# Will this change to a Trainium2 kernel pass its check?

The kernel runs 3 model parts in a row (gemma, jetmoe, whisper) on the 8 cores of one Trainium2 chip. It is written with Tile and Bass and kept as a source tree under src/, which a build step joins into one file. The check builds it, runs it in the instruction-level simulator with the race detector on, and compares the outputs with a reference. The source before the change passes.

## The change

~~~diff
--- a/src/common/ring.py
+++ b/src/common/ring.py
@@ -5,6 +5,7 @@
     first: int
     sources: list
     window: int = None
+    parts: int = 1
     def listed(self):
         return self.ring.holding(self.first, self.first + len(self.sources))
     def load(self, sync):
@@ -12,26 +13,38 @@
         for i, (src, shape) in enumerate(self.sources, self.first):
             if i >= ring.count:
                 sync.wait_ge(ring.freed, i - ring.count + 1)
-            if self.window and i >= self.window:
-                ring.take(sync, i - self.window)
             size = 1
             for extent in shape:
                 size *= extent
             dst = ring.slots[i % ring.count][:, 0:size]
             if len(shape) == 2:
                 dst = dst.rearrange("p (a d) -> p a d", a=shape[0])
-            sync.dma_start(out=dst, in_=src).then_inc(ring.fed[i % ring.count], 16)
+            step = dst.shape[1] // self.parts
+            for at in range(0, dst.shape[1], step):
+                if self.window and len(ring.dues) >= self.window:
+                    sync.wait_ge(*ring.dues[-self.window])
+                sem = ring.due(i)
+                sync.dma_start(out=dst[:, at : at + step], in_=src[:, at : at + step]).then_inc(sem, 16)
 class Ring:
     def __init__(self, sems, count):
         self.count, self.slots = count, []
         self.fed = sems.many("fed", count)
         self.freed = sems.one("freed")
+        self.counts = [0] * count
+        self.dues = []
+        self.complete = {}
     def holding(self, first, end):
         return [self.slots[i % self.count] for i in range(first, min(end, first + self.count))]
-    def feed(self, first, sources, window=None):
-        return Feed(self, first, sources, window)
+    def feed(self, first, sources, window=None, parts=1):
+        return Feed(self, first, sources, window, parts)
+    def due(self, i):
+        n = i % self.count
+        self.counts[n] += 16
+        self.complete[i] = self.fed[n], self.counts[n]
+        self.dues.append(self.complete[i])
+        return self.fed[n]
     def take(self, engine, i):
-        engine.wait_ge(self.fed[i % self.count], 16 * (i // self.count + 1))
+        engine.wait_ge(*self.complete[i])
         return self.slots[i % self.count]
 class Signals:
     def __init__(self):
--- a/src/jetmoe/config.py
+++ b/src/jetmoe/config.py
@@ -27,7 +27,7 @@
 N_PIECES = ND * F // PIECE
 BLOCKS_PER_PIECE = PIECE // P
 RING = 11
-EARLY = 5
+EARLY = 7
 BLOCKS_BEFORE = 11
 GROUPS = ((0, 6), (6, 4), (10, 3), (13, 3))
 N_GROUPS = len(GROUPS)
--- a/src/jetmoe/loads.py
+++ b/src/jetmoe/loads.py
@@ -14,8 +14,8 @@
     k.stream.aside(
         k.nc.scalar, [(k.gates_own[b::TB, :], k.ins["gates"][bass.ds(first + P * b, QOWN), :]) for b in range(TB)]
     )
-def load_ring(k, first, end, after=None, window=None):
-    k.stream.section(f"ring{first}", [k.ring.feed(first, k.pieces[first:end], window)], after=after)
+def load_ring(k, first, end, **how):
+    k.stream.section(f"ring{first}", [k.ring.feed(first, k.pieces[first:end], **how)])
 def keep_own_rows(k):
     for _, rank in k.net.topology.arms(POOL):
         for b in range(TB):
--- a/src/jetmoe/order.py
+++ b/src/jetmoe/order.py
@@ -102,6 +102,7 @@
     k.arrivals.append(send_rows(k, LAST))
     for i in range(LAST):
         collect(k, i)
+def last_sums(k):
     sum_batch(k, LAST)
     collect(k, LAST)
 def end(k):
--- a/src/schedule.py
+++ b/src/schedule.py
@@ -1,6 +1,6 @@
 from src.common.handover import in_place, to_everyone
 from src.common.order import Warm, look_back
-from src.gemma.config import NG, NT
+from src.gemma.config import NT
 from src.gemma.order_attention import attention_half
 from src.gemma.down import output_columns, store as store_gemma
 from src.gemma.plan import place_output
@@ -9,8 +9,8 @@
 from src.jetmoe.config import D as D_JETMOE, EARLY, LAST, OWN, RING, TB, batch_columns
 from src.jetmoe.loads import load_gates, load_ring, weight_pieces
 from src.jetmoe.order import (
-    begin_start, end, fall_back, first_part, fourth_part, gather, last_rows, last_tiles, load_counts, projections, rows,
-    second_part, shared_tile, third_part, turn_half,
+    begin_start, end, fall_back, first_part, fourth_part, gather, last_rows, last_sums, last_tiles, load_counts,
+    projections, rows, second_part, shared_tile, third_part, turn_half,
 )
 from src.jetmoe.plan import add_slots, place_gates, place_last_bank, place_ring
 from src.whisper.config import D as D_WHISPER
@@ -19,29 +19,30 @@
     background, before_x, cross_half, first_norm, first_residual, mlp_half as whisper_mlp, queries, self_attention,
 )
 from src.whisper.plan import open_exchange, place_first, place_late, place_middle, place_small, place_x
-def early_pieces(j, end):
+def early_pieces(j, end, window=1):
     first = len(j.ring.slots)
     add_slots(j, end)
-    load_ring(j, first, end, window=2)
+    load_ring(j, first, end, window=window, parts=4)
 def gemma(g, j):
     attention_half(g)
     place_gates(j)
     load_gates(j)
     first_units(g)
     other_units(g, 1)
+    j.pieces = weight_pieces(j.ins)
+    place_ring(j)
+    early_pieces(j, 2)
     other_units(g, 2)
 def gemma_to_jetmoe(g, j):
     place_output(g)
     j.x = in_place(g.out_all, D_JETMOE)
-    j.pieces = weight_pieces(j.ins)
-    place_ring(j)
-    look_back(g.nc, [g.hid[NT - 1, NG - 1]])
     early_pieces(j, 3)
     down_tile(g, 0)
     first_part(j)
-    early_pieces(j, EARLY)
+    early_pieces(j, 5, window=8)
     down_tile(g, 1)
     second_part(j)
+    early_pieces(j, EARLY)
     down_tile(g, 2)
     third_part(j)
     down_tile(g, 3, lambda: fourth_part(j))
@@ -94,13 +95,15 @@
     last_rows(j)
     place_middle(w)
     background(w)
-    end(j)
 def whisper(j, w):
+    def expert_layer_end():
+        last_sums(j)
+        end(j)
+        place_late(w)
     open_exchange(w)
     place_small(w)
-    place_late(w)
     first_norm(w)
-    self_attention(w)
+    self_attention(w, expert_layer_end)
     first_residual(w)
     store(j, 0)
     queries(w)
--- a/src/whisper/order.py
+++ b/src/whisper/order.py
@@ -40,7 +40,7 @@
     evacuate_qk(k)
     swap_c(k)
     project_qkv(k, 2)
-def self_attention(k):
+def self_attention(k, meanwhile):
     run = k.bg.run
     self_transposes(k)
     run("T00 T01")
@@ -55,6 +55,7 @@
     k.warm(1, 0)
     self_mix_o(k)
     gather_mix_o(k)
+    meanwhile()
     run("K00b")
     self_transposes_c(k)
     run("T10")
~~~

## Review

The diff changes place_ring's position, the ring's semaphore counts, and the order of end, last_sums and place_late. Where are place_ring and place_late defined and called across src, and which other code calls take, feed, freed or holding on the ring?

~~~text
$ grep -rnE 'place_ring|add_slots|place_late|load_ring|early_pieces|\.feed\(|ring\.take|\.freed|\.holding\(|ring\.slots|last_sums|place_last_bank|\bEARLY\b|\.listed\(|look_back' src
src/jetmoe/down.py:31:        piece = k.ring.take(k.nc.tensor, 2 * N_PIECES + n)
src/jetmoe/down.py:40:            p.signal(mm, *(sems + [p.freed] * ((a, c) == order[-1])))
src/jetmoe/down.py:72:    slots = k.ring.holding(2 * N_PIECES, 2 * N_PIECES + len(DOWN))
src/jetmoe/down.py:99:        k.nc.gpsimd.wait_ge(p.freed, SEND_BEHIND)
src/jetmoe/config.py:30:EARLY = 5
src/jetmoe/plan.py:31:def place_ring(k):
src/jetmoe/plan.py:33:def add_slots(k, end):
src/jetmoe/plan.py:34:    for n in range(len(k.ring.slots), end):
src/jetmoe/plan.py:35:        k.ring.slots.append(k.map.tile(f"slot{n}", f"slot{n}", [P, PIECE]))
src/jetmoe/plan.py:47:def place_last_bank(k):
src/jetmoe/routed.py:15:        self.freed = k.ring.freed
src/jetmoe/routed.py:69:    slots = k.ring.holding(0, N_PIECES)
src/jetmoe/routed.py:81:    slots = k.ring.holding(N_PIECES, 2 * N_PIECES)
src/jetmoe/loads.py:17:def load_ring(k, first, end, after=None, window=None):
src/jetmoe/loads.py:18:    k.stream.section(f"ring{first}", [k.ring.feed(first, k.pieces[first:end], window)], after=after)
src/whisper/order.py:1:from src.common.order import Background, look_back
src/whisper/order.py:147:    look_back(k.nc, [k.x_landing, *k.w_qkv, *k.w_ck, *k.mem[:4], k.w_oO, k.w_oC, k.rowsB, k.rowsO, k.b_up])
src/whisper/plan.py:65:def place_late(k):
src/schedule.py:2:from src.common.order import Warm, look_back
src/schedule.py:9:from src.jetmoe.config import D as D_JETMOE, EARLY, LAST, OWN, RING, TB, batch_columns
src/schedule.py:10:from src.jetmoe.loads import load_gates, load_ring, weight_pieces
src/schedule.py:15:from src.jetmoe.plan import add_slots, place_gates, place_last_bank, place_ring
src/schedule.py:21:from src.whisper.plan import open_exchange, place_first, place_late, place_middle, place_small, place_x
src/schedule.py:22:def early_pieces(j, end):
src/schedule.py:23:    first = len(j.ring.slots)
src/schedule.py:24:    add_slots(j, end)
src/schedule.py:25:    load_ring(j, first, end, window=2)
src/schedule.py:37:    place_ring(j)
src/schedule.py:38:    look_back(g.nc, [g.hid[NT - 1, NG - 1]])
src/schedule.py:39:    early_pieces(j, 3)
src/schedule.py:42:    early_pieces(j, EARLY)
src/schedule.py:57:    place_last_bank(j)
src/schedule.py:68:    look_back(g.nc, [g.out_all[NT - 1]])
src/schedule.py:69:    add_slots(j, RING)
src/schedule.py:70:    load_ring(j, EARLY, RING)
src/schedule.py:77:    load_ring(j, RING, None)
src/schedule.py:101:    place_late(w)
src/common/stream.py:41:                done.setdefault((self.began, 1), []).extend(load.listed())
src/common/order.py:17:def look_back(nc, tiles):
src/common/ring.py:9:        return self.ring.holding(self.first, self.first + len(self.sources))
(46 lines in all)
~~~

The result showed take called in src/jetmoe/down.py line 31 and schedule.py calling load_ring in three places, but not take in routed.py. From these schedule.py lines: what stands between the moved calls, and where do last_rows, place_last_bank and end run?

~~~text
$ cat -n src/schedule.py | sed -n '21,100p'
21	from src.whisper.plan import open_exchange, place_first, place_late, place_middle, place_small, place_x
22	def early_pieces(j, end):
23	    first = len(j.ring.slots)
24	    add_slots(j, end)
25	    load_ring(j, first, end, window=2)
26	def gemma(g, j):
27	    attention_half(g)
28	    place_gates(j)
29	    load_gates(j)
30	    first_units(g)
31	    other_units(g, 1)
32	    other_units(g, 2)
33	def gemma_to_jetmoe(g, j):
34	    place_output(g)
35	    j.x = in_place(g.out_all, D_JETMOE)
36	    j.pieces = weight_pieces(j.ins)
37	    place_ring(j)
38	    look_back(g.nc, [g.hid[NT - 1, NG - 1]])
39	    early_pieces(j, 3)
40	    down_tile(g, 0)
41	    first_part(j)
42	    early_pieces(j, EARLY)
43	    down_tile(g, 1)
44	    second_part(j)
45	    down_tile(g, 2)
46	    third_part(j)
47	    down_tile(g, 3, lambda: fourth_part(j))
48	    begin_start(j)
49	    turn_half(j, 0, 0)
50	    last_share(g)
51	    gather(j, 0)
52	    output_columns(g, 2)
53	    turn_half(j, 0, 1)
54	    gather(j, 1)
55	    turn_half(j, 1, 0)
56	    output_columns(g, 3)
57	    place_last_bank(j)
58	    turn_half(j, 1, 1)
59	    shared_tile(j, 0)
60	    gather(j, 2)
61	    turn_half(j, 2, 0)
62	    shared_tile(j, 1)
63	    turn_half(j, 2, 1)
64	    load_counts(j)
65	    end_gemma(g)
66	def jetmoe(g, j, w):
67	    store_gemma(g, range(NT - 1))
68	    look_back(g.nc, [g.out_all[NT - 1]])
69	    add_slots(j, RING)
70	    load_ring(j, EARLY, RING)
71	    store_gemma(g, [NT - 1])
72	    last_tiles(j)
73	    g.map.free("rows")
74	    j.map.free("hidden")
75	    fall_back(j)
76	    j.map.free("keep", "temp")
77	    load_ring(j, RING, None)
78	    place_x(w)
79	    projections(j, w.x_landing)
80	def jetmoe_to_whisper(j, w):
81	    def hand_on(k, i):
82	        cols = batch_columns(i)
83	        n = min(cols.stop, D_WHISPER) - cols.start
84	        if n > 0:
85	            to_everyone(k.ex, w.x_landing, slice(cols.start, cols.start + n), k.near[i][0:OWN:TB, 0, 0:n])
86	    rows(j)
87	    place_first(w)
88	    load_first(w)
89	    w.warm = Warm(w, j.warm.zeros)
90	    before_x(w)
91	    for i in range(LAST):
92	        sum_batch(j, i)
93	        hand_on(j, i)
94	    last_rows(j)
95	    place_middle(w)
96	    background(w)
97	    end(j)
98	def whisper(j, w):
99	    open_exchange(w)
100	    place_small(w)
~~~

The earlier grep pointed to src/jetmoe/plan.py lines 31 to 47 for the ring placement and the last bank. Which names do the slots, the last bank and the other jetmoe tiles take on the memory map?

~~~text
$ cat -n src/jetmoe/plan.py | sed -n '1,75p'
1	from src.common.arena import Space
2	from src.common.ring import Ring
3	from src.common.types import F32, I32, N_CORES, P
4	from src.jetmoe.config import (
5	    BATCHES, CAP, D, DSL, E, FSJ, FSL, IN_SBUF, ND, NF, N_BANKS, OWN, PIECE, RING, T, TB, batch_width,
6	)
7	def place_gates(k):
8	    k.gates = k.map.tile("gates", "gates", [P, TB, E])
9	    k.gT16 = k.map.tile("gates", "gT16", [P, ND])
10	def place_early(k):
11	    m: Space = k.map
12	    k.ws = m.tile("shared", "ws", [P, 2, ND, FSL])
13	    k.wsd = m.tile("shared", "wsd", [P, FSJ, DSL])
14	    k.gates_own = m.tile("early", "gates_own", [OWN, E])
15	    k.lower = m.tile("early", "lower", [P, P])
16	    k.iota1 = m.tile("early", "iota1", [P, CAP], F32)
17	    k.before = m.tile("early", "before", [P, E + 1])
18	    k.pair = m.tile("early", "pair", [P, OWN])
19	    k.is_mine = m.tile("early", "is_mine", [P, E], F32)
20	    k.total = m.tile("early", "total", [P, E])
21	    k.gT = m.tile("early", "gT", [P, ND], F32)
22	    k.pos1 = m.tile("early", "pos1", [P, TB, E], F32)
23	    k.pick = m.tile("early", "pick", [P, TB, CAP])
24	    k.starts = m.tile("early", "starts", [1, E + 1], I32)
25	    k.weigh = m.tile("early", "weigh", [P, 2, OWN])
26	    k.groups = m.tile("early", "groups", [P, N_CORES + 1])
27	    k.limit = m.tile("early", "limit", [N_CORES + 1, 1], F32)
28	    k.flag = m.tile("early", "flag", [1, 1], I32)
29	    k.ssq = m.tile("early", "ssq", [P, TB], F32)
30	    k.rstd = m.tile("early", "rstd", [P, TB], F32)
31	def place_ring(k):
32	    k.ring = Ring(k.sems, RING)
33	def add_slots(k, end):
34	    for n in range(len(k.ring.slots), end):
35	        k.ring.slots.append(k.map.tile(f"slot{n}", f"slot{n}", [P, PIECE]))
36	def place_start(k):
37	    m = k.map
38	    k.xT = m.tile("xT", "xT", [P, ND, T])
39	    k.sx = m.tile("rows", "sx", [P, D])
40	    k.hT = m.tile("rows", "hT", [P, ND, CAP])
41	    k.hsT = m.tile("rows", "hsT", [P, 2, T])
42	    k.s_send = m.tile("rows", "s_send", [P, TB, DSL])
43	    k.slot_rstd = m.tile("rows", "slot_rstd", [P, CAP], F32)
44	    k.hs_last = m.tile("rows", "hs_last", [P, FSL])
45	    k.sg_last = m.tile("rows", "sg_last", [P, FSL], F32)
46	    k.bank = [None, *(m.bank("all", [P, 512], turn=i) for i in range(1, N_BANKS))]
47	def place_last_bank(k):
48	    k.bank[0] = k.map.bank("all", [P, 512])
49	def place_experts(k):
50	    m = k.map
51	    k.hs_all = m.tile("hs_all", "hs_all", [P, FSJ, T])
52	    k.y_recv = [m.tile("arrive", f"y_recv{i}", [P, 2, batch_width(i)]) for i in range(len(BATCHES))]
53	    k.near, k.far = [], []
54	    for i, in_sbuf in enumerate(IN_SBUF):
55	        n, rows = batch_width(i), T - in_sbuf * OWN
56	        k.near.append(m.tile("near", f"near{i}", [P, in_sbuf // 2, n]))
57	        k.far.append([k.nc.dram_tensor(f"far{i}", [rows, n], k.near[i].dtype)] if rows else [])
58	    k.sg = m.tile("sg", "sg", [P, NF, CAP], F32)
59	def place_routed(k):
60	    k.map.free("xT")
61	    k.hid = k.map.tile("routed", "hid", [P, NF, CAP])
62	    k.yw = k.map.tile("routed", "yw", [P, ND, 2, N_CORES, 16])
63	def place_send(k):
64	    k.map.free("shared")
65	    k.y_send = [k.map.tile("send", f"y_send{i}", [P, 2, batch_width(i)]) for i in range(len(BATCHES))]
66	def open_exchange(k, *hand_over):
67	    landing = [k.hs_all, k.sx[0:OWN, :], *k.y_recv, *k.near, *(far for fars in k.far for far in fars), *hand_over]
68	    k.ex = k.net.open(landing, sends=3 + 2 * len(BATCHES) + len(hand_over) * 2, lanes=7)
~~~

Before the change schedule.py has look_back at line 38, between place_ring and down_tile, and the diff removes it; plan.py lines 33 to 35 take each slot from a map region named slotN. Following that name: what frees the slot regions and the neighbouring regions?

~~~text
$ grep -rnE 'slot|map\.free|\.bank\(|\"late\"|Space\(|\.region|\"out\"|Arena|\.banks|\.carve' src
src/jetmoe/dispatch.py:17:    return k.bank[k.map.banks("x_turned")][:].bitcast(BF16).rearrange("p (j t) -> p j t", j=ND // 2)
src/jetmoe/dispatch.py:30:    return SUMS.one([k.bank[b] for b in k.map.banks("gathered")], j)
src/jetmoe/dispatch.py:37:def slot_scales_prepare(k):
src/jetmoe/dispatch.py:44:def slot_scales(k):
src/jetmoe/dispatch.py:45:    out = k.bank[k.map.banks("gathered")[-1]][:, 2 * STRIDE : 2 * STRIDE + CAP]
src/jetmoe/dispatch.py:47:    copy(k.nc, DVE, k.slot_rstd[:], out)
src/jetmoe/dispatch.py:51:            k.hT[:, j, :], gather_place(k, j), k.gT[:, j : j + 1], k.slot_rstd[:], ALU.mult, ALU.mult
src/jetmoe/dispatch.py:56:            ignore(k.tc, done, k.squares, "the slots' scales come from the squares already")
src/jetmoe/down.py:9:from src.jetmoe.routed import slots_matmul
src/jetmoe/down.py:14:    b, slot = down_place(blk)
src/jetmoe/down.py:15:    return slots_matmul(
src/jetmoe/down.py:16:        k, SUMS.one(k.bank[b:], slot), w, k.hid[:, fb, :],
src/jetmoe/down.py:17:        first=fb == 0, start=fb == 0 and slot == 0, stop=fb == NF - 1,
src/jetmoe/down.py:72:    slots = k.ring.holding(2 * N_PIECES, 2 * N_PIECES + len(DOWN))
src/jetmoe/down.py:78:        (p.full[3], 1): [k.hid, *slots],
src/jetmoe/route.py:39:def number_slots(k):
src/jetmoe/route.py:41:    k.route_ps = k.map.bank("route", [P, 512])
src/jetmoe/route.py:70:def load_slots_in_use(k):
src/jetmoe/route.py:71:    (k.n_slots,) = load_values(k, k.starts[0:1, E : E + 1], [PE], 16, CAP, CLAMPED)
src/jetmoe/shared.py:6:    return k.bank[k.map.banks("shared")]
src/jetmoe/shared.py:27:    return k.bank[k.map.banks("shared_turned")][:].bitcast(BF16)[:, 0 : 2 * P]
src/jetmoe/shared.py:45:    banks = k.map.banks("shared_rows")
src/jetmoe/order.py:8:    evacuate_gathered, evacuate_tile, gather_tile, norm_scale, slot_scales, slot_scales_prepare, sum_squares,
src/jetmoe/order.py:16:    count_routed, load_slots_in_use, load_window_starts, make_tables, number_slots, owner_totals, pick_mine,
src/jetmoe/order.py:32:    number_slots(k)
src/jetmoe/order.py:48:    k.map.free("route")
src/jetmoe/order.py:62:    load_slots_in_use(k)
src/jetmoe/order.py:71:    slot_scales_prepare(k)
src/jetmoe/order.py:73:    slot_scales(k)
src/jetmoe/order.py:96:    k.map.free(*(f"slot{i}" for i in range(RING)), "sg", "hs_all")
src/jetmoe/order.py:101:    k.map.free("routed")
src/jetmoe/order.py:109:    k.map.free("rows", "early", "send", "arrive")
src/jetmoe/plan.py:33:def add_slots(k, end):
src/jetmoe/plan.py:34:    for n in range(len(k.ring.slots), end):
src/jetmoe/plan.py:35:        k.ring.slots.append(k.map.tile(f"slot{n}", f"slot{n}", [P, PIECE]))
src/jetmoe/plan.py:43:    k.slot_rstd = m.tile("rows", "slot_rstd", [P, CAP], F32)
src/jetmoe/plan.py:46:    k.bank = [None, *(m.bank("all", [P, 512], turn=i) for i in range(1, N_BANKS))]
src/jetmoe/plan.py:48:    k.bank[0] = k.map.bank("all", [P, 512])
src/jetmoe/plan.py:60:    k.map.free("xT")
src/jetmoe/plan.py:64:    k.map.free("shared")
(163 lines in all)
~~~

That grep gave the frees in src/jetmoe/order.py at lines 48, 96, 101 and 109 but no slot addresses. Where are the map's tile, bank and free methods defined, and where do the region names slot, send and arrive get offsets?

~~~text
$ grep -rnE 'def (tile|bank|banks|free|section|aside|take|many|one)\b|slot\{|Region|Group\(|Place\(|class |turn=|"arrive"|"send"' src/common
src/common/registers.py:7:class CoreIndex:
src/common/arena.py:10:class Arena:
src/common/arena.py:25:    def tile(self, layer, region, name, shape, dtype):
src/common/arena.py:33:    def bank(self, layer, bank, shape, dtype, name):
src/common/arena.py:37:class Space:
src/common/arena.py:40:    def tile(self, region, name, shape, dtype=BF16):
src/common/arena.py:44:    def free(self, *regions):
src/common/arena.py:47:    def banks(self, what):
src/common/arena.py:49:    def bank(self, what, shape, dtype=F32, turn=0):
src/common/spread.py:20:class SplitSpread:
src/common/stream.py:7:class Load:
src/common/stream.py:22:class Stream:
src/common/stream.py:35:    def section(self, name, loads, after=None, window=None):
src/common/stream.py:65:    def aside(self, engine, pieces):
src/common/order.py:24:class Warm:
src/common/order.py:32:class Background:
src/common/constants.py:2:class Constants:
src/common/plan.py:36:    return {f"slot{i}": span for i, span in enumerate(spans)}
src/common/plan.py:46:    "arrive": (_GEMMA["h2"][0], 8192),
src/common/plan.py:54:    "send": (_GEMMA["work"][0], 8192),
src/common/plan.py:78:    "late2": _on("arrive", 0, 8192),
src/common/ring.py:3:class Feed:
src/common/ring.py:24:class Ring:
src/common/ring.py:33:    def take(self, engine, i):
src/common/ring.py:36:class Signals:
src/common/ring.py:44:class Blocks:
src/common/matmul.py:39:class Accumulators:
src/common/matmul.py:42:    def one(self, banks, n):
src/common/exchange.py:15:class Arrival:
src/common/exchange.py:20:class Exchange:
src/common/exchange.py:32:class Block:
src/common/context.py:6:class Semaphores:
src/common/context.py:9:    def one(self, name):
src/common/context.py:13:    def many(self, name, count):
src/common/context.py:17:class Program:
src/common/context.py:26:class Layer:
src/common/topology.py:5:class Topology:
~~~

That result pointed to src/common/plan.py, where line 36 spreads the slots over spans, line 46 puts arrive on h2 and line 78 puts late2 on arrive. Which byte ranges do slots 0 to 6, hid, work and the whisper regions take?

~~~text
$ cat -n src/common/plan.py | sed -n '1,80p'
1	SBUF_BYTES = 212_832
2	BANK_BYTES = 2048
3	N_BANKS = 8
4	def _stack(base, sizes):
5	    spans = {}
6	    for name, size in sizes.items():
7	        spans[name] = (base, size)
8	        base += size
9	    return spans
10	def _end(spans, name):
11	    return sum(spans[name])
12	_GEMMA = _stack(
13	    0,
14	    {
15	        "hid0": 18432,
16	        "hid1": 18432,
17	        "hid2": 18432,
18	        "hid3": 18432,
19	        "wo": 9216,
20	        "h2": 18432,
21	        "wr": 9216,
22	        "w0": 24576,
23	        "w1": 24576,
24	        "w2": 24576,
25	        "work": 22400,
26	        "keep": 4288,
27	        "gates": 256,
28	    },
29	)
30	_ALL = {"const": (_end(_GEMMA, "gates"), 1568)}
31	_GEMMA["w1_down"] = (_GEMMA["w1"][0], 8064)
32	_GEMMA["rows"] = (_GEMMA["w2"][0], 18432)
33	_GEMMA["mine"] = (_end(_GEMMA, "rows"), 4736)
34	def _slots(*places):
35	    spans = [(_GEMMA[name][0] + offset + 8192 * i, 8192) for name, offset, count in places for i in range(count)]
36	    return {f"slot{i}": span for i, span in enumerate(spans)}
37	_JETMOE = {
38	    **_slots(("w1", 8064, 2), ("wr", 0, 1), ("hid0", 0, 2), ("hid1", 0, 2), ("hid2", 0, 2), ("hid3", 0, 2)),
39	    "shared": (_GEMMA["work"][0], 16896),
40	    "early": (_GEMMA["work"][0] + 16896, 5504),
41	    "gates": _GEMMA["gates"],
42	    "route": (_GEMMA["h2"][0], 4512),
43	    "hidden": (_GEMMA["h2"][0], 3200),
44	    "zeros": (_GEMMA["wr"][0] + 8192, 1024),
45	    "hs_all": (_GEMMA["hid3"][0] + 16384, 11264),
46	    "arrive": (_GEMMA["h2"][0], 8192),
47	    "near": (_GEMMA["h2"][0] + 8192, 10240),
48	    "xT": (_GEMMA["w0"][0], 16384),
49	    "routed": (_GEMMA["w0"][0], 16384),
50	    "rows": (_GEMMA["w0"][0] + 16384, 16256),
51	    "sg": (_GEMMA["rows"][0], 14784),
52	    "temp": (_GEMMA["mine"][0], 3584),
53	    "keep": _GEMMA["keep"],
54	    "send": (_GEMMA["work"][0], 8192),
55	    "dense_a": (_GEMMA["hid3"][0] + 16384, 11264),
56	    "dense_b": (_GEMMA["rows"][0], 11264),
57	    "dense_w": (_GEMMA["h2"][0], 18432),
58	}
59	def _on(name, offset, size):
60	    return (_JETMOE[name][0] + offset, size)
61	_WHISPER = {
62	    "x": (_end(_JETMOE, "temp"), 2560),
63	    "load1": _on("sg", 0, 18432),
64	    "load2": _on("hs_all", 0, 11264),
65	    "load3": _on("shared", 8192, 8704),
66	    "keep": _on("keep", 0, 4288),
67	    "temp": _on("temp", 0, 3584),
68	    "w_mid": _on("slot5", 0, 18432),
69	    "w_up": _on("slot7", 0, 18432),
70	    "w_down": _on("slot3", 0, 18432),
71	    "memT": _on("slot9", 0, 16384),
72	    "kv": _on("routed", 0, 16384),
73	    "land": _on("slot0", 0, 16384),
74	    "small": _on("slot2", 0, 8192),
75	    "residual": _on("early", 0, 5504),
76	    "late1": _on("rows", 0, 12288),
77	    "residual2": _on("rows", 12288, 3968),
78	    "late2": _on("arrive", 0, 8192),
79	}
80	PLAN = {"all": _ALL, "gemma": _GEMMA, "jetmoe": _JETMOE, "whisper": _WHISPER}
~~~

The first part of src/common/plan.py holds the byte ranges; the grep showed no bank table in it. Which banks and which order of turns does the rest of the same file list for each layer?

~~~text
$ cat -n src/common/plan.py | sed -n '81,145p'
81	BANKS = {
82	    "gemma": {
83	        "xT": (0, 1, 6),
84	        "k": 2,
85	        "v": 3,
86	        "q": (4, 5),
87	        "rot": 7,
88	        "scores": 6,
89	        "pT": 1,
90	        "mix": 7,
91	        "g_a2": 0,
92	        "g_m2": 2,
93	        "y": (2, 3),
94	        "row_y": 1,
95	        "row_x": 7,
96	        "row_z": 0,
97	        "sum_y": 0,
98	        "sum_x": 6,
99	        "sum_z": 0,
100	        "x1T": 0,
101	        "r2": 6,
102	        "w_gate": (4, 2),
103	        "w_up": (5, 3),
104	        "w_gate_section": (0, 2, 4),
105	        "w_up_section": (1, 3, 5),
106	        "y2": (6, 7),
107	    },
108	    "jetmoe": {
109	        "route": 5,
110	        "weigh": 4,
111	        "all": tuple(range(N_BANKS)),
112	        "x_turned": 6,
113	        "shared": 0,
114	        "shared_turned": 6,
115	        "shared_rows": (6, 7),
116	        "gathered": (1, 2, 3, 4, 5, 7),
117	        "cut": ({"vector": 0, "scalar": 1}, {"vector": 2, "scalar": 3}, {"vector": 4}, {"scalar": 5}),
118	        "turned": ((6, 7), (6, 7), (6, 7), (6, 7)),
119	        "sums": ({"vector": 0, "scalar": 1}, {"vector": 2, "scalar": 3}, {"vector": 0}, {"scalar": 1}),
120	    },
121	    "whisper": {
122	        "ln_rows": 5,
123	        "b_qkv": 4,
124	        "hT": (7, 5),
125	        "x_own": 3,
126	        "qk": 6,
127	        "v": 7,
128	        "qkT": 5,
129	        "qkcT": 7,
130	        "self_scores": (6, 5, 7),
131	        "self_pT": 6,
132	        "self_mix": 5,
133	        "memT": (0, 1),
134	        "kv": (2, 3, 4),
135	        "kv_last": (6, 7),
136	        "columns": (5, 6),
137	        "gram": 7,
138	        "cq_rows": 0,
139	        "cq_gb": 5,
140	        "cq": 7,
141	        "cqT": 7,
142	        "cqcT": 5,
143	        "cross_scores": (0, 3),
144	        "cross_pT": (0, 1, 3, 4),
145	        "norm": 0,
~~~

The plan lists whisper memT in banks 0 and 1, kv in 2, 3 and 4, and the fourth entry of jetmoe's sums in bank 1. The diff runs background before last_sums. Where do jetmoe's tiles take their banks or regions, and which lines place them?

~~~text
$ grep -rnE 'def (sum_batch|collect|last_rows|end|place_\w+|background|\w*sums\w*)\(|banks\(|bank\(\"|\"(late1|late2|residual2?|w_mid|w_up|w_down|load1|load2|load3|small|land|w0|w1|w1_down|hid[0-9]?)\"|hid\{|w\{|sum_bank|\.bank\[' src
src/jetmoe/dispatch.py:17:    return k.bank[k.map.banks("x_turned")][:].bitcast(BF16).rearrange("p (j t) -> p j t", j=ND // 2)
src/jetmoe/dispatch.py:30:    return SUMS.one([k.bank[b] for b in k.map.banks("gathered")], j)
src/jetmoe/dispatch.py:45:    out = k.bank[k.map.banks("gathered")[-1]][:, 2 * STRIDE : 2 * STRIDE + CAP]
src/jetmoe/down.py:16:        k, SUMS.one(k.bank[b:], slot), w, k.hid[:, fb, :],
src/jetmoe/down.py:47:    sums = SUMS.of_bank(k.bank[b], n)
src/jetmoe/down.py:62:        tb = k.bank[b][:].bitcast(BF16)
src/jetmoe/down.py:69:    src, dst = k.bank[TURN_BANKS[g][u]][:].bitcast(BF16)[:, 0:width], k.y_send[i][:, u, at : at + width]
src/jetmoe/down.py:102:    tiles = [k.y_send[LAST], k.yw, k.const.ident, *(k.bank[b] for b in {b for g in some for b in TURN_BANKS[g]})]
src/jetmoe/config.py:50:        "w_up": (EIGHT, None, None),
src/jetmoe/config.py:51:        "w_down": (EIGHT, None, None),
src/jetmoe/overflow.py:47:        sum_rows(k, k.bank[0][:, ts(b, P)], scratch)
src/jetmoe/overflow.py:48:    copy(nc, DVE, wide[:], k.bank[0][:])
src/jetmoe/overflow.py:56:            for n, name in enumerate(("w_gate", "w_up")):
src/jetmoe/overflow.py:59:                accumulate(nc, k.bank[n][:], [(w[n][:, j, :], k.xT[:, j, :]) for j in range(ND)])
src/jetmoe/overflow.py:61:            gated(nc, AF.Silu, out, k.bank[0][:], k.bank[1][:], wide[:], (act[:], act[:], up[:]))
src/jetmoe/overflow.py:69:        src = k.ins["w_down"][:, :, :].rearrange("o (fb p) d -> p (o fb) d", p=P)
src/jetmoe/overflow.py:72:            ps = k.bank[2 + b % 2][:, 0:CHUNK]
src/jetmoe/route.py:41:    k.route_ps = k.map.bank("route", [P, 512])
src/jetmoe/shared.py:6:    return k.bank[k.map.banks("shared")]
src/jetmoe/shared.py:27:    return k.bank[k.map.banks("shared_turned")][:].bitcast(BF16)[:, 0 : 2 * P]
src/jetmoe/shared.py:45:    banks = k.map.banks("shared_rows")
src/jetmoe/shared.py:46:    return k.bank[banks[b % len(banks)]][:, 0:DSL]
src/jetmoe/order.py:27:    k.warm = Warm(k, make_zeros(k, "zeros"), lambda bank: k.bank[bank])
src/jetmoe/order.py:99:def last_rows(k):
src/jetmoe/order.py:107:def end(k):
src/jetmoe/plan.py:7:def place_gates(k):
src/jetmoe/plan.py:10:def place_early(k):
src/jetmoe/plan.py:31:def place_ring(k):
src/jetmoe/plan.py:36:def place_start(k):
src/jetmoe/plan.py:46:    k.bank = [None, *(m.bank("all", [P, 512], turn=i) for i in range(1, N_BANKS))]
src/jetmoe/plan.py:47:def place_last_bank(k):
src/jetmoe/plan.py:48:    k.bank[0] = k.map.bank("all", [P, 512])
src/jetmoe/plan.py:49:def place_experts(k):
src/jetmoe/plan.py:59:def place_routed(k):
src/jetmoe/plan.py:61:    k.hid = k.map.tile("routed", "hid", [P, NF, CAP])
src/jetmoe/plan.py:63:def place_send(k):
src/jetmoe/routed.py:55:def gate_banks():
src/jetmoe/routed.py:59:    for b, fs in gate_banks():
src/jetmoe/routed.py:60:        src, dst = SUMS.of_bank(k.bank[b], fs.stop - fs.start), k.sg[:, fs, :]
src/jetmoe/routed.py:63:    for b, fs in gate_banks():
(239 lines in all)
~~~

The list was cut before it reached the whisper lines, but it showed jetmoe's last_rows at order.py line 99 and end at line 107. Where do the bank names sums, memT, kv and kv_last, and the regions late1, residual and small stand, and where is sum_batch defined?

~~~text
$ grep -rnE '"(sums|memT|kv|kv_last|late1|late2|residual2?|small)"|def (sum_batch|collect|background)\(|cross_kv|import .*sum_batch|m(ap)?\.free\("(rows|early|send|arrive)' src
src/jetmoe/config.py:35:CUT_BANKS, TURN_BANKS, SUM_BANKS = (BANKS["jetmoe"][name] for name in ("cut", "turned", "sums"))
src/jetmoe/route.py:62:    sums = tile("route", "sums", [P, 2], F32)
src/jetmoe/order.py:109:    k.map.free("rows", "early", "send", "arrive")
src/jetmoe/combine.py:51:def sum_batch(k, i):
src/jetmoe/combine.py:58:def collect(k, i):
src/whisper/cross_attn.py:14:    full = k.map.tile("late1", "cq_full", [2, CW], F32)
src/whisper/cross_attn.py:29:    tmp = k.map.tile("late1", "cq_tmp", [T, CW], F32)
src/whisper/cross_kv.py:8:        pt = k.map.bank("memT", [P, 5, P], BF16, turn=half)
src/whisper/cross_kv.py:63:    k.kv_banks, turns = "kv", count()
src/whisper/mlp.py:32:    tot, nmean = sum_of_shares(k, k.ST2, k.map.tile("late1", "ln3_tot", [T, 4], F32))
src/whisper/mlp.py:35:    rstd = k.map.tile("late1", "ln3_rstd", [T, 1], F32)[:]
src/whisper/order.py:10:from src.whisper.cross_kv import kv_units, reads, swap_k, swap_v
src/whisper/order.py:27:def background(k):
src/whisper/order.py:76:    k.res1 = residual(k, "residual", k.xb, 4, 0, "res1")
src/whisper/order.py:96:    k.kv_banks = "kv_last"
src/whisper/order.py:97:    k.res2 = residual(k, "residual2", k.x1f, 5, 2, "res2", more=6)
src/whisper/plan.py:48:    k.memT = m.tile("memT", "memT", [P, NK, HF])
src/whisper/plan.py:49:    k.kn = m.tile("kv", "kn", [P, 2 * HF])
src/whisper/plan.py:50:    k.vn = m.tile("kv", "vn", [P, NF, 320])
src/whisper/plan.py:51:    k.kco = m.tile("kv", "kco", [P, HF])
src/whisper/plan.py:54:    k.hT = m.tile("small", "hT", [P, NK, T])
src/whisper/plan.py:55:    k.sP = m.tile("small", "sP", [T, 3, T])
src/whisper/plan.py:56:    k.qkT = m.tile("small", "qkT", [P, 2, T])
src/whisper/plan.py:57:    k.qkcT = m.tile("small", "qkcT", [64, 2, T])
src/whisper/plan.py:58:    k.sPT = [m.tile("small", f"sPT{n}", [T, 2 - n, T]) for n in range(2)]
src/whisper/plan.py:59:    k.mixO = m.tile("small", "mixO", [P, T])
src/whisper/plan.py:60:    k.mixC = m.tile("small", "mixC", [32, T])
src/whisper/plan.py:61:    k.s_mx, k.s_nm, k.s_sum, k.s_rl = (m.tile("small", "s_" + n, [T, 3], F32) for n in ("mx", "nm", "sum", "rl"))
src/whisper/plan.py:62:    k.sel = m.tile("small", "sel", [120, 2, P])
src/whisper/plan.py:63:    k.tok = m.tile("small", "tok", [120, 2, T])
src/whisper/plan.py:64:    k.tokC = m.tile("small", "tokC", [120, TC])
src/whisper/plan.py:67:    k.PT = m.tile("late1", "PT", [P, 12, 240])
src/whisper/plan.py:68:    k.cq_rows = m.tile("late1", "cq_rows", [2, 2, CW])
src/whisper/plan.py:69:    k.row_of = m.tile("late1", "row_of", [2, 2, T])
src/whisper/plan.py:70:    k.cq_gb = m.tile("late1", "cq_gb", [T, 2, CW], F32)
src/whisper/plan.py:71:    k.cq = m.tile("late1", "cq", [T, CW])
src/whisper/plan.py:72:    k.c_mx, k.c_nm, k.c_rl = (m.tile("late1", n, [120, 2], F32) for n in ("c_mx", "c_nm", "c_rl"))
src/whisper/plan.py:73:    k.c_sum = m.tile("late1", "c_sum", [120, 3], F32)
src/whisper/plan.py:74:    k.c_R = m.tile("late1", "c_R", [120, 2, T])
src/whisper/plan.py:75:    k.c_RC = m.tile("late1", "c_RC", [120, TC])
(71 lines in all)
~~~

The bank names sums, cut and turned come from BANKS in src/jetmoe/config.py line 35, sum_batch starts at src/jetmoe/combine.py line 51, and whisper memT is taken at src/whisper/cross_kv.py line 8. In combine.py, which bank objects does a batch's sum use, and are they jetmoe's early tiles or freshly taken ones?

~~~text
$ cat -n src/jetmoe/combine.py | sed -n '1,70p'
1	from src.common.exchange import dealt
2	from src.common.handover import store_on_root
3	from src.common.matmul import copy, product, turn_out
4	from src.common.types import ACT, ALU, BF16, DVE, F32, P, SP, ts
5	from src.jetmoe.config import BATCHES, CAP, E, GROUPS, IN_SBUF, OWN, QOWN, SUM_BANKS, TB, WIN, batch_columns, in_batch
6	def owned_mask(k):
7	    k.mask_own = k.map.tile("route", "mask_own", [OWN, E], BF16)
8	    k.nc.vector.tensor_scalar(k.mask_own[:], k.gates_own[:], 0.0, None, ALU.not_equal)
9	def owned_products(k):
10	    for i, (lhsT, rhs) in enumerate(((k.own_before[:], k.total[:]), (k.lower[0:OWN, 0:OWN], k.mask_own[:]))):
11	        product(k.nc, k.route_ps[0:OWN, 32 + i * E : 32 + (i + 1) * E], lhsT, rhs)
12	def owned_positions(k):
13	    k.own_pos = k.map.tile("route", "own_pos", [OWN, 2, E], F32)
14	    copy(k.nc, DVE, k.own_pos[:].rearrange("m a e -> m (a e)"), k.route_ps[0:OWN, 32 : 32 + 2 * E])
15	def weigh_rows(k):
16	    nc, tile = k.nc, k.map.tile
17	    ext, loc, r1, weight = (tile("route", name, [OWN, E], F32) for name in ("ext", "loc", "r1", "weight"))
18	    nc.vector.tensor_scalar(ext[:], k.own_pos[:, 0, :], float(CAP - WIN), 0.0, ALU.subtract, ALU.max)
19	    nc.vector.tensor_tensor(loc[:], k.own_pos[:, 1, :], ext[:], ALU.add)
20	    nc.vector.scalar_tensor_tensor(r1[:], loc[:], 1.0, k.mask_own[:], ALU.add, ALU.mult)
21	    copy(nc, DVE, weight[:], k.gates_own[:])
22	    k.q = tile("route", "q", [OWN, 2, E, 16], BF16)
23	    index = k.iota1[0:OWN, 0:WIN].rearrange("p (u r) -> p u r", u=2)
24	    for e in range(E):
25	        nc.vector.tensor_scalar(
26	            k.q[:, :, e, :], index, r1[:, e : e + 1], weight[:, e : e + 1], ALU.is_equal, ALU.mult
27	        )
28	def weigh_turn(k):
29	    turn_out(k, "weigh", ACT, k.weigh[:], [k.q[:, u].rearrange("p e r -> p (e r)") for u in range(2)])
30	def send_rows(k, i):
31	    return k.ex.everyone(k.y_recv[i][:], k.y_send[i][:], tracked=i == 0, **dealt(2))
32	def sum_places(k, g):
33	    width, (_, at) = GROUPS[g][1] * P // len(SUM_BANKS[g]), in_batch(g)
34	    for n, (name, b) in enumerate(SUM_BANKS[g].items()):
35	        yield slice(at + n * width, at + (n + 1) * width), k.bank[b][0:OWN, 0:width], name
36	def start_sums(k, g):
37	    at = batch_columns(in_batch(g)[0]).start
38	    for cols, ob, _ in sum_places(k, g):
39	        sx = k.sx[:, at + cols.start : at + cols.stop]
40	        k.nc.tensor.matmul(ob, k.pair[:], sx, start=True, stop=False, skip_group_check=True)
41	def finish_sums(k, g):
42	    rows = k.y_recv[in_batch(g)[0]]
43	    for cols, ob, _ in sum_places(k, g):
44	        for u in range(2):
45	            k.nc.tensor.matmul(
46	                ob, k.weigh[:, u, :], rows[:, u, cols], start=False, stop=u == 1, skip_group_check=True
47	            )
48	def copy_sums(k, g):
49	    for cols, ob, name in sum_places(k, g):
50	        copy(k.nc, DVE if name == "vector" else ACT, k.near[in_batch(g)[0]][0:OWN, 0, cols], ob)
51	def sum_batch(k, i):
52	    for g in BATCHES[i]:
53	        start_sums(k, g)
54	    k.arrivals[i].wait()
55	    for g in BATCHES[i]:
56	        finish_sums(k, g)
57	        copy_sums(k, g)
58	def collect(k, i):
59	    near, far = k.near[i], k.far[i]
60	    def place(rank):
61	        if rank < IN_SBUF[i]:
62	            return near[ts(rank % 2, OWN), rank // 2, :]
63	        return far[0][ts(rank - IN_SBUF[i], OWN), :]
64	    landing = [near[:], *(rows[:, :] for rows in far)]
65	    k.ex.root(place, near[0:OWN, 0, :], landing, settle=i == len(BATCHES) - 1)
66	def store(k, i):
67	    cols, n = batch_columns(i), IN_SBUF[i] * QOWN
68	    out = k.out[:, cols].rearrange("(b q) f -> b q f", b=TB)
69	    near = [(out[b, 0:n, :].rearrange("(a q) f -> q a f", q=2 * QOWN), k.near[i][b:P:TB, :, :]) for b in range(TB)]
70	    far = [(out[:, n:P, :], rows[:, :].rearrange("(q b) f -> b q f", b=TB)) for rows in k.far[i]]
~~~

Lines 32 to 57 of combine.py use k.bank from plan.py lines 46 to 48; no new bank is taken for a sum, so line 51 works on jetmoe's held tiles. The grep named src/common/arena.py. What happens there to a tile when another layer takes its bank or an overlapping region?

~~~text
$ cat -n src/common/arena.py | sed -n '1,60p'
1	from src.common.plan import BANKS, BANK_BYTES, N_BANKS, PLAN, SBUF_BYTES
2	from src.common.types import BF16, F32, I32
3	_BYTES = {BF16: 2, F32: 4, I32: 4}
4	_ALIGN = 32
5	def bytes_of(shape, dtype):
6	    size = _BYTES[dtype]
7	    for n in shape[1:]:
8	        size *= n
9	    return -(-size // _ALIGN) * _ALIGN
10	class Arena:
11	    def __init__(self, sbuf, psum):
12	        self.sbuf, self.psum = sbuf, psum
13	        self.claims = {}
14	        self.names = set()
15	        self.bank_tiles = 0
16	    def claim(self, layer, region):
17	        key = layer, region
18	        if key not in self.claims:
19	            start, size = PLAN[layer][region]
20	            assert start % _ALIGN == 0 and start + size <= SBUF_BYTES, key
21	            for other, (lo, hi, _) in self.claims.items():
22	                assert start + size <= lo or hi <= start, f"{key} lies on {other}, which is not free"
23	            self.claims[key] = [start, start + size, 0]
24	        return self.claims[key]
25	    def tile(self, layer, region, name, shape, dtype):
26	        claim, size = self.claim(layer, region), bytes_of(shape, dtype)
27	        start, end, used = claim
28	        assert start + used + size <= end, f"{layer} {region}: no room for {name}, {used} + {size} of {end - start}"
29	        assert (layer, name) not in self.names, f"two tiles of {layer} are named {name}"
30	        self.names.add((layer, name))
31	        claim[2] += size
32	        return self.sbuf.tile(list(shape), dtype, name=f"{layer}_{name}", offset=start + used)
33	    def bank(self, layer, bank, shape, dtype, name):
34	        assert 0 <= bank and bank + -(-bytes_of(shape, dtype) // BANK_BYTES) <= N_BANKS
35	        self.bank_tiles += 1
36	        return self.psum.tile(list(shape), dtype, name=f"{layer}_{name}_{self.bank_tiles}", offset=bank * BANK_BYTES)
37	class Space:
38	    def __init__(self, arena, layer):
39	        self.arena, self.layer = arena, layer
40	    def tile(self, region, name, shape, dtype=BF16):
41	        return self.arena.tile(self.layer, region, name, shape, dtype)
42	    def tiles(self, region, specs):
43	        return {name: self.tile(region, name, *spec) for name, *spec in specs}
44	    def free(self, *regions):
45	        for region in regions:
46	            del self.arena.claims[self.layer, region]
47	    def banks(self, what):
48	        return BANKS[self.layer][what]
49	    def bank(self, what, shape, dtype=F32, turn=0):
50	        bank = BANKS[self.layer].get(what, what)
51	        bank = bank[turn % len(bank)] if isinstance(bank, tuple) else bank
52	        return self.arena.bank(self.layer, bank, shape, dtype, what)
~~~

Arena lines 33 to 36 put a bank tile at its bank's offset with no claim, so banks are not checked as lines 21 and 22 check regions. Following whisper's memT from src/whisper/cross_kv.py line 8: which of banks 0 and 1 do units T00 and T01, run ahead of meanwhile in the diff, take?

~~~text
$ cat -n src/whisper/cross_kv.py | sed -n '1,80p'
1	from itertools import count
2	from src.common.matmul import accumulate, affine, copy, turn
3	from src.common.types import ACT, ALU, BF16, DVE, P, ts
4	from src.whisper.config import HF, NF, NK
5	from src.whisper.prologue import vector_units
6	def transpose(k, f, half):
7	    def unit():
8	        pt = k.map.bank("memT", [P, 5, P], BF16, turn=half)
9	        k.last = turn(k.nc, k.const.ident, [(pt[:, a, :], k.mem[f][:, 5 * half + a :: NK]) for a in range(5)])
10	        dst = k.memT[:, 5 * half : 5 * half + 5, ts(f, P)]
11	        return lambda: copy(k.nc, (DVE, ACT)[half], dst, pt[:])
12	    return unit
13	def k_heads(k, f, n, bank):
14	    cell = {}
15	    dst, bias = k.kn[:, HF * n + 128 * f : HF * n + 128 * f + 128], k.b_ckf[:, n : n + 1]
16	    cols = slice(192 * n, 192 * n + 128)
17	    def multiply(half):
18	        pairs = [(k.w_ck[half][:, a, cols], k.memT[:, 5 * half + a, ts(f, P)]) for a in range(5)]
19	        k.last = accumulate(k.nc, cell["ps"][:], pairs, first=half == 0, last=half == 1)
20	    def first():
21	        cell["ps"] = bank([P, P])
22	        multiply(0)
23	    def second():
24	        multiply(1)
25	        ps = cell["ps"]
26	        if n == 0:
27	            return lambda: k.nc.vector.tensor_scalar(out=dst, in0=ps[:], scalar1=bias, scalar2=None, op0=ALU.add)
28	        return lambda: affine(k.nc, ACT, dst, ps[:], 1.0, bias)
29	    def whole():
30	        first()
31	        return second()
32	    return first, second, whole
33	def k_middle(k, f, bank):
34	    def unit():
35	        ps = bank([P, P])
36	        for a in range(NK):
37	            for b in range(2):
38	                k.nc.tensor.matmul(
39	                    ps[64 * b : 64 * b + 64, :], lhsT=k.w_ck[a // 5][:, a % 5, 128:192],
40	                    rhs=k.memT[:, a, ts(f + b, P)], start=a == 0, stop=a == NK - 1,
41	                )
42	        def out():
43	            for b in range(2):
44	                half = slice(64 * b, 64 * b + 64)
45	                affine(k.nc, ACT, k.kco[0:64, ts(f + b, P)], ps[half, :], 1.0, k.b_ckf[half, 2:3])
46	        return out
47	    return unit
48	def v_frames(k, f, bank):
49	    cell = {}
50	    def pairs(half):
51	        return [(k.memT[:, 5 * half + a, ts(f, P)], k.w_cv[half][:, a, :]) for a in range(5)]
52	    def first():
53	        cell["ps"] = bank([P, 320])
54	        k.last = accumulate(k.nc, cell["ps"][:], pairs(0), last=False)
55	    def second():
56	        ps = cell["ps"]
57	        k.last = accumulate(k.nc, ps[:], pairs(1), first=False)
58	        return lambda: k.nc.vector.tensor_tensor(out=k.vn[:, f, :], in0=ps[:], in1=k.b_cvb[:], op=ALU.add)
59	    return first, second
60	def reads(name, pending):
61	    return pending[0] == "T" and name[0] != "T" and pending[1] == name[1]
62	def kv_units(k):
63	    k.kv_banks, turns = "kv", count()
64	    def bank(shape):
65	        return k.map.bank(k.kv_banks, shape, turn=next(turns))
66	    units = vector_units(k, bank)
67	    for f in range(NF):
68	        v = v_frames(k, f, bank)
69	        for n in range(2):
70	            units[f"T{f}{n}"] = transpose(k, f, n)
71	            for part, unit in zip(("a", "b", ""), k_heads(k, f, n, bank)):
72	                units[f"K{f}{n}{part}"] = unit
73	            units[f"V{f}{n}"] = v[n]
74	        if f % 2 == 0:
75	            units[f"M{f}"] = k_middle(k, f, bank)
76	    return units
77	def swap_k(k, lo, hi):
78	    at = slice(128 * lo, 128 * hi)
79	    def moves(par):
80	        other = (1 - par) * HF
~~~

T00 takes bank 0 and T01 takes bank 1 through line 8 of cross_kv.py, and the diff places meanwhile after run of both. What remains open is the w1 overlap of slots 0 and 1, the new ring counts as lowered, and how Tile treats a late use of a replaced bank. What does the check report?

## Verdict

1. The change splits the early ring loads, moves those of pieces 0, 1, 5 and 6 earlier, and moves the last sums, end and place_late into whisper's self_attention, after gather_mix_o.
2. Ring counts: each part adds 16 to its slot's semaphore, and take waits for the recorded total of piece i. The window waits on an earlier part's total. No fault was seen in the diff, but the queue as lowered was not read.
3. Memory: slots 0 and 1 span w1 + 8064 to w1 + 24448 (plan.py lines 34 to 38). Arena lines 21 and 22 refuse an overlap with an unfreed claim. Whether w1 is free after other_units(g, 1) was not read, so this is open. It is weighed as likely sound.
4. Banks: sum_places (combine.py lines 32 to 35) picks k.bank[b] for the sums, tiles taken once in jetmoe/plan.py lines 46 to 48. The plan's sums give the fourth group bank 1 (plan.py line 119). Before, last_rows ran sum_batch for LAST ahead of background and self_attention.
5. Now self_attention runs T00 and T01 ahead of meanwhile. T01 is transpose(k, 0, 1), and cross_kv.py line 8 takes memT with turn 1, which is bank 1. Arena lines 33 to 36 hold no claim on a bank.
6. The new bank tile likely waits for the release of k.bank[1], whose last use is the later sum. That sum stands behind the transposes on the tensor engine, so each waits for the other. This weighs most: likely a deadlock. Tile's own rule was not read.

Forecast: deadlock.

## The check

~~~text
tile_stack_gemma_jetmoe_whisper_b.py: 50 modules, 3239 lines
E   concourse.bass_interp.DeadlockException: Deadlock detected!
E   Tile whisper_memT_125_8225 (needed by I-8226, InstMatmult from src/common/matmul.py:28) is waiting for a slot of tag 'offset=0 bytes=2048 bufs=1 align_bytes=32' of pool 'psum' (bufs=1); all of that tag's slots are held by jetmoe_all_114_4244.
E   If the tiles on a line above must be live at the same time, raise bufs= for their tag or give some of them another tag.
E   If tiles on the same bytes must be live at the same time, give one of them other bytes, for example with offset= or a larger ring window.
Core 0 deadlocked waiting for tile slot whisper_memT_125_8225 (space=PSUM, bytes=262144, tag=Some("offset=0 bytes=2048 bufs=1 align_bytes=32_psum_98")) in I-8226
(cores stuck: [0]; every core's waits and its program are in check.log)
1 failed
~~~

## Finding the cause

The message names whisper_memT_125 at offset 0 of the psum pool, so bank 0, and its slot is held by jetmoe_all_114. Which units does self_attention in src/whisper/order.py run ahead of meanwhile?

~~~text
$ cat -n src/whisper/order.py | sed -n '20,99p'
20	)
21	def before_x(k):
22	    k.nc.scalar.preload_act_table_set("natural_log_exp_and_others")
23	    constants(k)
24	    core_registers(k)
25	    feature_columns(k, k.rowsA, k.lnA, k.map.bank("ln_rows", [P, NK, 2]))()
26	    qkv_bias(k)
27	def background(k):
28	    k.bg = Background(k, kv_units(k), reads)
29	    k.late = late_loads(k)
30	    k.middle = middle_loads(k)
31	def first_norm(k):
32	    load_second(k, ln1_normalize(k))
33	    k.warm(5, 4)
34	    ln1_transpose(k)
35	    k.warm(4, 4)
36	    out = residual_columns(k)
37	    project_qkv(k, 0)
38	    project_qkv(k, 1)
39	    out()
40	    evacuate_qk(k)
41	    swap_c(k)
42	    project_qkv(k, 2)
43	def self_attention(k, meanwhile):
44	    run = k.bg.run
45	    self_transposes(k)
46	    run("T00 T01")
47	    self_scores(k, 0)
48	    self_scores(k, 1)
49	    evacuate_v(k)
50	    run("k_bias K00a K01a")
51	    k.warm(2, 0)
52	    self_softmax(k, 0)
53	    self_softmax(k, 1)
54	    self_mix_transpose(k, (0, 1))
55	    k.warm(1, 0)
56	    self_mix_o(k)
57	    gather_mix_o(k)
58	    meanwhile()
59	    run("K00b")
60	    self_transposes_c(k)
61	    run("T10")
62	    self_scores(k, 2)
63	    run("T11")
64	    self_softmax(k, 2)
65	    run("K01b T20")
66	    self_mix_transpose(k, (2,))
67	    k.warm(1, 4)
68	    self_mix_c(k)
69	    gather_mix_c(k)
70	    row_tables(k)
71	    clear_middle_head(k)
72	    run("K10 K11 T21")
73	    k.stream.behind(k.middle[0], k.last)
74	def first_residual(k):
75	    run = k.bg.run
76	    run("M0 own K20")
77	    k.res1 = residual(k, "residual", k.xb, 4, 0, "res1")
78	    o_projection(k, lambda: run("K21 T30"), lambda: run("T31"))
79	def queries(k):
80	    bg = k.bg
81	    bg.run("norms K30")
82	    k.stream.behind(k.middle[1], k.last)
83	    bg.run("T40 K31")
84	    fold_cq(k)
85	    bg.loads += k.late
86	    bg.run("T41 M2")
87	    spread_cq(k)
88	    bg.run("K40")
89	    swap_k(k, 0, 4)
90	    bg.run("T50 T51 K41")
91	    cross_q(k)
92	    bg.run("K50 K51 M4 v_bias", load=False)
93	    swap_cq(k)
94	    cross_q_tiles(k)
95	    bg.settle()
96	    swap_k(k, 4, 6)
97	    k.kv_banks = "kv_last"
98	    k.res2 = residual(k, "residual2", k.x1f, 5, 2, "res2", more=6)
99	def value(k, f, load=True):
~~~

Line 46 runs T00 and T01 ahead of meanwhile at line 58, and lines 51 and 55 call warm with 0 as last argument. The banks of the other steps are not shown by those lines. What does Warm in src/common/order.py do with that argument?

~~~text
$ cat -n src/common/order.py | sed -n '1,80p'
1	from concourse import mybir
2	from src.common.types import P
3	def run(steps, count=None):
4	    while count is None or count > 0:
5	        try:
6	            next(steps)
7	        except StopIteration:
8	            return
9	        if count is not None:
10	            count -= 1
11	def start_after(tc, what, earlier, reason="keep bulk loads out of the exchange's way"):
12	    data = mybir.DependencyInfo(mybir.DependencyClass.Sync, mybir.DependencyReason.DATA)
13	    tc.add_manual_dep(what, earlier.ins.name, data, reason=reason)
14	def ignore(tc, later, earlier, reason):
15	    for one in earlier:
16	        tc.declare_no_dep(later.ins, one.ins, reason=reason)
17	def look_back(nc, tiles):
18	    nc.sync.keepalive_nop([nc.sync.lower_ap(tile[:]) for tile in tiles])
19	WIDTH = 512
20	def make_zeros(k, region):
21	    zeros = k.map.tile(region, "zeros", [P, WIDTH])
22	    k.nc.vector.memset(zeros[:], 0.0)
23	    return zeros
24	class Warm:
25	    def __init__(self, k, zeros, place=None):
26	        self.k, self.zeros = k, zeros
27	        self.place = place or (lambda bank: k.map.bank(bank, [P, WIDTH]))
28	    def __call__(self, count, bank):
29	        out, zeros = self.place(bank), self.zeros
30	        for _ in range(count):
31	            self.k.nc.tensor.matmul(out[:], zeros[:, 0:P], zeros[:], start=True, stop=True)
32	class Background:
33	    def __init__(self, k, units, needs):
34	        self.k, self.units, self.needs = k, units, needs
35	        self.evacuate, self.pending = None, ""
36	        self.loads = []
37	    def run(self, names, load=True):
38	        for name in names.split():
39	            assert not self.pending or not self.needs(name, self.pending), (name, self.pending)
40	            after = self.units.pop(name)()
41	            self.settle()
42	            self.evacuate, self.pending = after, name
43	            if self.loads and load:
44	                self.k.stream.behind([self.loads.pop(0)], self.k.last)
45	    def settle(self):
46	        if self.evacuate:
47	            self.evacuate()
48	        self.evacuate, self.pending = None, ""
~~~

The jetmoe side is needed as well: in src/jetmoe/order.py, what do last_rows, last_sums and end do around line 99, and which frees come with them?

~~~text
$ cat -n src/jetmoe/order.py | sed -n '76,116p'
76	    evacuate_gathered(k, range(4, BLOCKS_BEFORE))
77	    for b in range(last):
78	        shared_turn(k, b, k.hs[b])
79	    keep_own_rows(k)
80	def fall_back(k):
81	    with k.tc.If(k.overflows > 0, label="dense"):
82	        dense(k)
83	def projections(k, *hand_over):
84	    place_experts(k)
85	    k.p = Pipeline(k)
86	    open_exchange(k, *hand_over)
87	    gate_section(k, k.p)
88	    arrivals = shared_gather(k)
89	    place_routed(k)
90	    up_section(k, k.p)
91	    for arrival in arrivals:
92	        arrival.wait()
93	    place_send(k)
94	def rows(k):
95	    down_section(k, k.p)
96	    k.map.free(*(f"slot{i}" for i in range(RING)), "sg", "hs_all")
97	    shared_rows_exchange(k)
98	    k.arrivals = [send_rows(k, i) for i in range(LAST)]
99	def last_rows(k):
100	    last_rows_section(k, k.p)
101	    k.map.free("routed")
102	    k.arrivals.append(send_rows(k, LAST))
103	    for i in range(LAST):
104	        collect(k, i)
105	def last_sums(k):
106	    sum_batch(k, LAST)
107	    collect(k, LAST)
108	def end(k):
109	    k.ex.settle()
110	    k.map.free("rows", "early", "send", "arrive")
~~~

The sum places depend on BATCHES and GROUPS, which src/jetmoe/config.py defines. Which groups does the last batch hold, and so which banks of the plan's sums do the late sums write?

~~~text
$ cat -n src/jetmoe/config.py | sed -n '22,75p'
22	PER_BANK = 3
23	SUMS = Accumulators(PER_BANK, CAP, STRIDE)
24	N_BANKS = 8
25	UNIT = 2048
26	PIECE = 2 * UNIT
27	N_PIECES = ND * F // PIECE
28	BLOCKS_PER_PIECE = PIECE // P
29	RING = 11
30	EARLY = 7
31	BLOCKS_BEFORE = 11
32	GROUPS = ((0, 6), (6, 4), (10, 3), (13, 3))
33	N_GROUPS = len(GROUPS)
34	DOWN_BANKS = ((0, 3), (3, 3), (6, 2), (8, 2), (10, 3), (13, 3))
35	CUT_BANKS, TURN_BANKS, SUM_BANKS = (BANKS["jetmoe"][name] for name in ("cut", "turned", "sums"))
36	BATCHES = ((0,), (1,), (2, 3))
37	LAST = 2
38	IN_SBUF = (2, 4, 8)
39	DOWN = (
40	    [(r, 2, 0, 16) for r in range(0, 10, 2)]
41	    + [(r, 4, 0, 6) for r in range(10, 22, 4)]
42	    + [(r, 6, 6, 4) for r in range(10, 22, 6)]
43	    + [(r, 4, 10, 6) for r in range(10, 22, 4)]
44	)
45	COMPLETE = (7, 9, 12, 12)
46	SEND_BEHIND = 2 * N_PIECES + COMPLETE[1]
47	def input_shard_spec():
48	    return {
49	        "w_gate": (EIGHT, None, None),
50	        "w_up": (EIGHT, None, None),
51	        "w_down": (EIGHT, None, None),
52	        "w_sg": (None, EIGHT),
53	        "w_su": (None, EIGHT),
54	        "w_sd": (None, EIGHT),
55	    }
56	def batch_columns(i):
57	    first, (last, n) = GROUPS[BATCHES[i][0]][0], GROUPS[BATCHES[i][-1]]
58	    return slice(first * P, (last + n) * P)
59	def batch_width(i):
60	    return batch_columns(i).stop - batch_columns(i).start
61	def in_batch(g):
62	    i = next(i for i, groups in enumerate(BATCHES) if g in groups)
63	    return i, GROUPS[g][0] * P - batch_columns(i).start
~~~

The last batch holds groups 2 and 3 (config.py line 36), so banks 0 and 1, and Warm takes a fresh bank 0 too. The change also settles jetmoe's exchange after whisper's is opened, by open_exchange(w) in src/schedule.py. What does open in src/common/exchange.py share between two exchanges?

~~~text
$ cat -n src/common/exchange.py | sed -n '1,80p'
1	import concourse.bass as bass
2	from concourse.kernels.custom_comms import collective
3	from src.common.topology import Topology
4	from src.common.types import ALL, ALU, POOL, as_ap
5	RING = 42
6	EVERY_PAIR = 16
7	def _dims(n):
8	    return " ".join("abcd"[:n])
9	def slots(n):
10	    return dict(repeat=f"R p {_dims(n)} -> S p R {_dims(n)}")
11	def stacked(n):
12	    return dict(repeat=f"R p {_dims(n)} -> S (R p) {_dims(n)}")
13	def dealt(n):
14	    return dict(rearrange=f"R (S p) {_dims(n)} -> S (R p) {_dims(n)}")
15	class Arrival:
16	    def __init__(self, block, slot, count, landing):
17	        self.block, self.slot, self.count, self.landing = block, slot, count, landing
18	    def wait(self):
19	        self.block.cc.wait_inc(self.slot, self.count, acquire=self.landing)
20	class Exchange:
21	    STREAMS = 4
22	    def __init__(self, tc):
23	        self.tc, self.nc = tc, tc.nc
24	        self.topology = Topology(tc)
25	        self.opened = 0
26	    def open(self, outs, sends, lanes, ledger=False):
27	        block = Block(self, f"stream{self.opened % self.STREAMS}", outs, sends, lanes, ledger, first=not self.opened)
28	        self.opened += 1
29	        return block
30	    def sum_to_owners(self, parts, mine):
31	        collective(self.tc, "ReduceScatter", ALU.add, ALL, ins=[parts], outs=[mine])
32	class Block:
33	    def __init__(self, net, stream, outs, sends, lanes, ledger, first):
34	        self.net, self.nc, self.ledger = net, net.nc, ledger
35	        n = RING if first else sends + lanes
36	        self.block = net.tc.collective(
37	            replica_groups=ALL, shared_outs=[as_ap(o) for o in outs], sems=n, stream=stream
38	        )
39	        self.cc = self.block.__enter__()
40	        slots = list(self.cc.sems)[n - sends - lanes :]
41	        self.arrivals, self.lanes = slots[:sends], slots[sends:]
42	        self.unread = []
43	        self.unread_by_root = []
44	    @property
45	    def last_send(self):
46	        return self.cc.last_trigger
47	    def _sent(self):
48	        if self.block is not None:
49	            self.block.__exit__(None, None, None)
50	            self.block = None
51	    def _lane(self):
52	        if self.ledger:
53	            return self.lanes[0]
54	        lane = self.lanes.pop(0)
55	        self.lanes.append(lane)
56	        while any(u[0] is lane for u in self.unread):
57	            self._settle_oldest()
58	        return lane
59	    def everyone(self, dst, src, tracked=False, **pattern):
60	        slot, how = self.arrivals.pop(0), {}
61	        if not tracked:
62	            lane = how["local_sem"] = self._lane()
63	            self.unread.append((lane, self.nc.gpsimd.remote_dma_broadcast_local_sem_inc, [src]))
64	        count = self.cc.remote_dma_broadcast_einops(dst, src, remote_sem=slot, **how, **pattern)
65	        self._sent()
66	        return Arrival(self, slot, count, [dst])
67	    def both(self, piece):
68	        return self.swap(lambda parity: [(flip, [piece(parity)]) for flip in (1, 0)])
69	    def swap(self, moves):
70	        slot, lane, topology = self.arrivals.pop(0), self._lane(), self.net.topology
71	        for arm, rank in topology.arms(POOL):
72	            chosen, transfers = moves(rank % 2), []
73	            for n, (flip, pieces) in enumerate(chosen):
74	                peer = topology.peer(arm, rank ^ flip).pa
75	                to = [([src], [bass.Dst(dst, rid=peer.rid, pnc=peer.pnc, write_sem=slot.sem)]) for dst, src in pieces]
76	                mask = topology.share(arm, rank ^ flip, n, len(chosen))
77	                copy = dict(pieces=to, alu_op=bass.HOSTGEN_ALU_COPY)
78	                transfers.append(bass.RemoteDMATransfer(dma_engine_mask=mask, **copy))
79	            self.cc.remote_dma_fused(transfers, local_sem=lane)
80	        every = [piece for parity in range(2) for _, pieces in moves(parity) for piece in pieces]
~~~

Which whisper tiles does the moved place_late of src/whisper/plan.py take?

~~~text
$ cat -n src/whisper/plan.py | sed -n '40,105p'
40	    k.w_cq = m.tile("w_mid", "w_cq", [P, NK, CW])
41	    k.w_cv = [m.tile("w_mid", f"w_cv{n}", [P, 5, 320]) for n in range(2)]
42	    k.w_coO = m.tile("w_mid", "w_coO", [P, N_CORES, CW])
43	    k.w_up = m.tile("w_up", "w_up", [P, NK, UP])
44	    k.w_coC = m.tile("w_up", "w_coC", [64, 4, CW])
45	    k.b_up = m.tile("w_up", "b_up", [1, UP])
46	    k.w_down = m.tile("w_down", "w_down", [P, NM, D])
47	    k.P = [m.tile(region, f"P{j}", [120, 2 * HF]) for j, region in enumerate(("w_up", "w_down"))]
48	    k.memT = m.tile("memT", "memT", [P, NK, HF])
49	    k.kn = m.tile("kv", "kn", [P, 2 * HF])
50	    k.vn = m.tile("kv", "vn", [P, NF, 320])
51	    k.kco = m.tile("kv", "kco", [P, HF])
52	def place_small(k):
53	    m = k.map
54	    k.hT = m.tile("small", "hT", [P, NK, T])
55	    k.sP = m.tile("small", "sP", [T, 3, T])
56	    k.qkT = m.tile("small", "qkT", [P, 2, T])
57	    k.qkcT = m.tile("small", "qkcT", [64, 2, T])
58	    k.sPT = [m.tile("small", f"sPT{n}", [T, 2 - n, T]) for n in range(2)]
59	    k.mixO = m.tile("small", "mixO", [P, T])
60	    k.mixC = m.tile("small", "mixC", [32, T])
61	    k.s_mx, k.s_nm, k.s_sum, k.s_rl = (m.tile("small", "s_" + n, [T, 3], F32) for n in ("mx", "nm", "sum", "rl"))
62	    k.sel = m.tile("small", "sel", [120, 2, P])
63	    k.tok = m.tile("small", "tok", [120, 2, T])
64	    k.tokC = m.tile("small", "tokC", [120, TC])
65	def place_late(k):
66	    m = k.map
67	    k.PT = m.tile("late1", "PT", [P, 12, 240])
68	    k.cq_rows = m.tile("late1", "cq_rows", [2, 2, CW])
69	    k.row_of = m.tile("late1", "row_of", [2, 2, T])
70	    k.cq_gb = m.tile("late1", "cq_gb", [T, 2, CW], F32)
71	    k.cq = m.tile("late1", "cq", [T, CW])
72	    k.c_mx, k.c_nm, k.c_rl = (m.tile("late1", n, [120, 2], F32) for n in ("c_mx", "c_nm", "c_rl"))
73	    k.c_sum = m.tile("late1", "c_sum", [120, 3], F32)
74	    k.c_R = m.tile("late1", "c_R", [120, 2, T])
75	    k.c_RC = m.tile("late1", "c_RC", [120, TC])
76	    k.norm = m.tile("late1", "norm", [P, T + TC], F32)
77	    k.cmixO = m.tile("late1", "cmixO", [P, T])
78	    k.cmixC = m.tile("late1", "cmixC", [64, TC])
79	    k.res3 = m.tile("late1", "res3", [T, CW], F32)
80	    k.spread3 = m.tile("late2", "spread3", [P, 2, T], F32)
81	    k.diag3 = m.tile("late2", "diag3", [T, 2, 2, T])
82	    k.hid = m.tile("late2", "hid", [P, NM, T])
83	    k.pre = m.tile("late2", "pre", [P, NM, T], F32)
84	    k.y3 = m.tile("late2", "y3", [P, NK, T])
85	    k.yc = m.tile("late2", "yc", [T, CW])
86	def open_exchange(k):
87	    m = k.map
88	    k.kx = m.tile("kv", "kx", [P, HF])
89	    k.kcr = m.tile("kv", "kcr", [P, HF])
90	    k.vr = m.tile("kv", "vr", [P, NF, 192])
91	    k.vo = m.tile("kv", "vo", [P, NF, P])
92	    k.qkc_in = m.tile("land", "qkc_in", [T, 2, 32])
93	    k.cqc = m.tile("land", "cqc", [T, 64])
94	    k.MO = m.tile("land", "MO", [P, N_CORES, T])
95	    k.MC = m.tile("land", "MC", [P, 2, T])
96	    k.X1, k.X2 = (m.tile("land", n, [P, NK, T]) for n in ("X1", "X2"))
97	    k.CO = m.tile("land", "CO", [P, N_CORES, T])
98	    k.CM = m.tile("land", "CM", [64, N_CORES, TC])
99	    k.ST1, k.ST2 = (m.tile("land", n, [T, N_CORES, 2], F32) for n in ("ST1", "ST2"))
100	    k.Y3 = m.tile("land", "Y3", [P, NK * T])
101	    k.OUT = m.tile("land", "OUT", [T, N_CORES, CW])
102	    landing = [
103	        k.qkc_in, k.cqc, k.MO, k.MC, k.X1, k.kx, k.kcr, k.vr, k.vo, k.CO, k.CM, k.X2, k.ST1, k.ST2, k.Y3, k.OUT,
104	    ]
105	    k.ex = k.net.open(landing, sends=19, lanes=1, ledger=True)
~~~

Two exchanges may be open together: exchange.py lines 26 to 29 give a new block one of 4 stream names in turn, and lines 38 to 41 its slots. The moved place_late takes late1 and late2, which lie on jetmoe's rows and arrive, and end frees those two. Banks 0 and 1 stay the conflict. Does a fresh pair of bank tiles in last_sums let the scheduler order the sums?

The message names whisper_memT_125 at offset 0 of psum, waiting for a slot held by jetmoe_all_114. Offset 0 is bank 0, and jetmoe takes that tile once, at src/jetmoe/plan.py line 48. BATCHES[LAST] holds groups 2 and 3, whose sums go to banks 0 and 1 through k.bank (combine.py lines 32 to 35). The change puts meanwhile() at src/whisper/order.py line 58, behind run("T00 T01") at line 46, where cross_kv.py line 8 takes new tiles on banks 0 and 1. When a tile is placed by offset, Tile holds its first write until any tile that was written before it on those bytes has been used for the last time (docs, Tile offsets), and for the older tile the late sum with its copy out is that last use. The sum stands behind the transposes on the tensor engine in the kernel's order, so neither can go first. warm(2, 0) and warm(1, 0) also take new tiles on bank 0 in between.

~~~diff
--- a/src/jetmoe/order.py
+++ b/src/jetmoe/order.py
@@ -102,7 +102,10 @@
     k.arrivals.append(send_rows(k, LAST))
     for i in range(LAST):
         collect(k, i)
+from src.common.types import P
 def last_sums(k):
+    for b in range(2):
+        k.bank[b] = k.map.bank("all", [P, 512], turn=b)
     sum_batch(k, LAST)
     collect(k, LAST)
 def end(k):
~~~

The slot deadlock on bank 0 should go, and bank 1 should not show the same one, as the late sums write tiles taken after T00, T01 and the warm products. The build likely finishes and the check likely passes. The two open exchanges and the early slots in w1 remain the less certain points.

~~~text
tile_stack_gemma_jetmoe_whisper_b.py: 50 modules, 3242 lines
Relative error of output 0 in the simulator: 7.878e-03
Relative error of output 1 in the simulator: 8.921e-03
Relative error of output 2 in the simulator: 1.002e-02
1 passed
~~~

The fix was run again with one part left out at a time (lines of the changed kernel):
- src/jetmoe/order.py:105: needed; without it: E   NameError: name 'P' is not defined
- src/jetmoe/order.py:106: needed; without it: E   concourse.bass_interp.DeadlockException: Deadlock detected!

## Why

The change calls meanwhile() at src/whisper/order.py line 58, behind run("T00 T01") at line 46. Those units write new memT tiles on banks 0 and 1, while the last batch's sums still use jetmoe's older k.bank[0] and k.bank[1]. At the build, Tile's scheduler reported a memT tile at offset 0 waiting for the slot held by jetmoe_all_114, whose late use stands behind that write in the kernel's order. With fresh tiles for both banks in last_sums the check passed; without them a deadlock returned. The runs do not separate bank 0 from bank 1.

In these runs, the last batch's sums deadlocked when placed behind T00 and T01 on bank tiles taken before them; on tiles taken after them, they passed.

Read before the verdict: src/schedule.py:21-100, src/jetmoe/plan.py:1-75, src/common/plan.py:1-80, src/common/plan.py:81-145, src/jetmoe/combine.py:1-70, src/common/arena.py:1-60, src/whisper/cross_kv.py:1-80.
